# Will this change to a Trainium2 kernel pass its check?

The kernel runs 3 model parts in a row (granite350, mixerl, yuan) on the 8 cores of one Trainium2 chip. It is written with Tile and Bass and kept as a source tree under src/, which a build step joins into one file. The check builds it, runs it in the instruction-level simulator with the race detector on, and compares the outputs with a reference. The source before the change passes.

## The change

~~~diff
--- a/src/order.py
+++ b/src/order.py
@@ -30,7 +30,7 @@
     ("add", 5), ("gate", 6), ("gscale", 6), ("gscale", 7), ("hid", 6), ("gate", 7), ("yscale",), ("hid", 7), ("ygate", 0), ("yrow",), ("ygate", 1),
     ("yact", 0), ("yact", 1), ("yhid", 0), ("ygate", 2), ("yact", 2), ("yhid", 1), ("ygate", 3), ("yact", 3), ("yhid", 2), ("ygate", 4), ("yact", 4),
     ("yhid", 3), ("ygate", 5), ("yact", 5), ("yhid", 4), ("hturn", 6), ("yhid", 5), ("down", 6), ("hturn", 7), ("dsend", 6), ("down", 7),
-    ("dsend", 7), ("ydn", 0, 0), ("ydn", 0, 1), ("ydn", 1, 0), ("ydn", 1, 1), ("add", 6), ("add", 7), ("home", 2), ("yadd", 0, 0), ("show", 0),
-    ("show", 1), ("yadd", 0, 1), ("yadd", 1, 0), ("yadd", 1, 1), ("show", 2), ("show", 3), ("show", 4),
+    ("dsend", 7), ("ydn", 0, 0), ("ydn", 0, 1), ("ydn", 1, 0), ("ydn", 1, 1), ("add", 6), ("add", 7), ("home", 2), ("yadd", 0, 0), ("yhome", 0, 0), ("show", 0),
+    ("show", 1), ("yadd", 0, 1), ("yhome", 0, 1), ("yadd", 1, 0), ("yhome", 1, 0), ("yadd", 1, 1), ("yhome", 1, 1), ("show", 2), ("show", 3), ("show", 4),
 ]
 
--- a/src/outputs.py
+++ b/src/outputs.py
@@ -1,5 +1,4 @@
 from src.common import home
-from src.common.exchange import PIECE
 from src.granite350.plan import OUT
 def kept(k):
     return k.t.g_yall0, k.t.g_yall1, k.t.g_yall2
@@ -12,14 +11,18 @@
         sends += [(left["y1", i], slots(m.m_yall[:, i]), m.m_y[:, i], k.y1_in) for i in range(3)]
     home.send(k, sends)
     return at
+def send_last(k, i, h, at, left):
+    home.send(k, [(left["y2", i, h], (k.t.y_yall0, k.t.y_yall1)[i][:, h], k.t.y_y[:, i, h], k.y2_in[i])])
+    return at
+SENDS = 15
 def show(k, g, at, left):
     inc = k.nc.gpsimd.sem_inc
     if g > 2:
-        k.nc.gpsimd.wait_ge(k.y2_in[g - 3], 2 * PIECE)
+        home.landed(k, [(k.y2_in[g - 3], 2)], SENDS if g == 4 else 0)
         inc(k.shown[f"y_yall{g - 3}"], 1)
         return at
     a, b = OUT[g]
-    home.landed(k, [(k.y0_in[g], b - a), *([(k.y1_in, 3)] if g == 1 else [])], 11 if g == 2 else 0)
+    home.landed(k, [(k.y0_in[g], b - a), *([(k.y1_in, 3)] if g == 1 else [])], 0)
     inc(k.shown[f"g_yall{g}"], 1)
     if g == 1:
         inc(k.shown["m_yall"], 1)
--- a/src/schedule.py
+++ b/src/schedule.py
@@ -4,7 +4,7 @@
 from src.mixerl import channels, finish as mixer_finish, norm, plan as mixer_plan, prepare as mixer_prepare, tokens
 from src.yuan import down, fold, gate, plan as yuan_plan
 STEPS = {
-    "consts": consts.emit, "clear": consts.clear, "home": outputs.send, "show": outputs.show,
+    "consts": consts.emit, "clear": consts.clear, "home": outputs.send, "yhome": outputs.send_last, "show": outputs.show,
     "prepare": prepare.fold, "others": prepare.others, "squares": scales.squares, "scales": scales.scales,
     "turn": front.turn, "project": front.project, "rotate": front.rotate, "split": front.split,
     "peak": attend.peak, "row": attend.row, "score": attend.score, "value": attend.value, "norm": attend.norm, "mix": attend.mix,
--- a/src/yuan/down.py
+++ b/src/yuan/down.py
@@ -1,4 +1,4 @@
-from src.common import banks, exchange, parts, stream
+from src.common import banks, parts, stream
 from src.common.isa import A, P
 from src.yuan.config import BLOCKS
 def down(k, i, h, at, left):
@@ -25,8 +25,7 @@
     (pe, act, dve, pool), bank = parts.collect(k, "y", q, at, left)
     nc.vector.wait_ge(k.pe, pe)
     nc.vector.tensor_tensor(out=m.y_y[:, i, h], in0=k.banks[bank][:, 0:P], in1=m.m_y[:, i], op=A.add).then_inc(k.dve, 1)
-    banks.give(left, bank, (k.dve, dve + 1))
-    nc.gpsimd.wait_ge(k.dve, dve + 1)
-    exchange.gather(k, (m.y_yall0, m.y_yall1)[i][:, h], m.y_y[:, i, h], k.y2_in[i])
+    left["y2", i, h] = (k.dve, dve + 1)
+    banks.give(left, bank, left["y2", i, h])
     return pe, act, dve + 1, pool
 
~~~

## Review

The change moves the last y gather into a home.send step and waits through home.landed. This read asks how src/outputs.py before the change sends, waits and counts.

~~~text
$ cat -n src/outputs.py | sed -n '1,60p'
1	from src.common import home
2	from src.common.exchange import PIECE
3	from src.granite350.plan import OUT
4	def kept(k):
5	    return k.t.g_yall0, k.t.g_yall1, k.t.g_yall2
6	def send(k, g, at, left):
7	    m = k.t
8	    a, b = OUT[g]
9	    slots = lambda x: x.rearrange("p (r d) -> p r d", r=8)
10	    sends = [(left["y0", t], slots(kept(k)[g][:, t - a]), m.g_y[:, t], k.y0_in[g]) for t in range(a, b)]
11	    if g == 1:
12	        sends += [(left["y1", i], slots(m.m_yall[:, i]), m.m_y[:, i], k.y1_in) for i in range(3)]
13	    home.send(k, sends)
14	    return at
15	def show(k, g, at, left):
16	    inc = k.nc.gpsimd.sem_inc
17	    if g > 2:
18	        k.nc.gpsimd.wait_ge(k.y2_in[g - 3], 2 * PIECE)
19	        inc(k.shown[f"y_yall{g - 3}"], 1)
20	        return at
21	    a, b = OUT[g]
22	    home.landed(k, [(k.y0_in[g], b - a), *([(k.y1_in, 3)] if g == 1 else [])], 11 if g == 2 else 0)
23	    inc(k.shown[f"g_yall{g}"], 1)
24	    if g == 1:
25	        inc(k.shown["m_yall"], 1)
26	    return at
27	def store(k, outs):
28	    tiles = lambda out: out.rearrange("(t p) d -> p t d", p=128)
29	    for out, (a, b), x in ((outs[0], OUT[0], kept(k)[0]), (outs[0], OUT[1], kept(k)[1]), (outs[1], (0, 3), k.t.m_yall), (outs[0], OUT[2], kept(k)[2])):
30	        k.nc.sync.dma_start(out=tiles(out)[:, a:b], in_=x[:])
31	    for i, (queue, x) in enumerate(((k.nc.scalar, k.t.y_yall0), (k.nc.sync, k.t.y_yall1))):
32	        queue.dma_start(out=outs[2][i * 128 : i * 128 + 128], in_=x[:].rearrange("p h r d -> p (h r d)"))
~~~

src/outputs.py lines 15 to 26 show the old show step waiting on y2_in with 2 pieces. This read asks what home.send and home.landed in src/common/home.py do, and how they count.

~~~text
$ cat -n src/common/home.py | sed -n '1,60p'
1	from concourse.replica_groups import get_cc_xor_peer_info
2	from src.common.isa import CORES
3	ARMS = 128
4	ENGINES = (16, 16, 16, 16, 8, 8, 8, 8)
5	TOTAL = sum(ENGINES)
6	def send(k, sends):
7	    g = k.nc.gpsimd
8	    for arm in g.switch_core_id(n=ARMS):
9	        rank = arm.logical % CORES
10	        home = get_cc_xor_peer_info(arm.logical, rank)
11	        assert home.peer_dma_mask.bit_count() == ENGINES[rank]
12	        for ready, slots, block, landed in sends:
13	            g.wait_ge(*ready)
14	            g.remote_dma(slots[:, rank], block, landed, k.posted, home.peer_pid, home.peer_routing_id, home.peer_dma_mask)
15	def landed(k, waits, posts):
16	    g = k.nc.gpsimd
17	    for arm in g.switch_core_id(n=ARMS):
18	        rank = arm.logical % CORES
19	        for sem, count in waits if rank == 0 else ():
20	            g.wait_ge(sem, count * TOTAL)
21	        if posts:
22	            g.wait_ge(k.posted, posts * ENGINES[rank])
~~~

src/outputs.py line 2 imports PIECE from src.common.exchange, and the change takes out exchange.gather. This read asks what gather issues, which semaphores it names and how sends are counted in src/common/exchange.py.

~~~text
$ cat -n src/common/exchange.py | sed -n '1,70p'
1	PIECE, CREDIT = 16, 16
2	def gather(k, out, mine, landed, pattern="R p f -> S p R f", **sizes):
3	    sent = k.nc.gpsimd.remote_dma_broadcast_einops(out, mine, remote_sem=landed, local_sem=k.sent, repeat=pattern, sizes=sizes or None)
4	    assert sent.ins.remote_sem_inc() == PIECE
5	    k.sends += 1
6	def scatter(k, out, mine, landed):
7	    sent = k.nc.gpsimd.remote_dma_broadcast_einops(out, mine, remote_sem=landed, local_sem=k.sent, rearrange="R p (S f) -> S p R f")
8	    assert sent.ins.remote_sem_inc() == PIECE
9	    k.sends += 1
10	def credit(k, sem):
11	    given = k.nc.gpsimd.remote_sem_update_broadcast(remote_sem=sem, local_sem=k.told)
12	    assert given.ins.remote_sem_inc() == CREDIT
13	    k.credits += 1
~~~

src/outputs.py waits on y2_in and home.send writes k.posted. This search asks where y2_in, y1_in, y0_in, posted, shown and the y_yall and y_y tiles are set.

~~~text
$ grep -rnE 'y2_in|y1_in|y0_in|posted|shown|y_yall|y_y\b|sends\b|\bARMS\b|ENGINES' src
src/main.py:13:        done = {(sem, 1): [tensors.pop(name)] for name, sem in k.shown.items()}
src/main.py:17:            nc.gpsimd.wait_ge(k.sent, k.sends * exchange.PIECE)
src/outputs.py:10:    sends = [(left["y0", t], slots(kept(k)[g][:, t - a]), m.g_y[:, t], k.y0_in[g]) for t in range(a, b)]
src/outputs.py:12:        sends += [(left["y1", i], slots(m.m_yall[:, i]), m.m_y[:, i], k.y1_in) for i in range(3)]
src/outputs.py:13:    home.send(k, sends)
src/outputs.py:18:        k.nc.gpsimd.wait_ge(k.y2_in[g - 3], 2 * PIECE)
src/outputs.py:19:        inc(k.shown[f"y_yall{g - 3}"], 1)
src/outputs.py:22:    home.landed(k, [(k.y0_in[g], b - a), *([(k.y1_in, 3)] if g == 1 else [])], 11 if g == 2 else 0)
src/outputs.py:23:    inc(k.shown[f"g_yall{g}"], 1)
src/outputs.py:25:        inc(k.shown["m_yall"], 1)
src/outputs.py:31:    for i, (queue, x) in enumerate(((k.nc.scalar, k.t.y_yall0), (k.nc.sync, k.t.y_yall1))):
src/common/kit.py:5:    k = SimpleNamespace(tc=tc, nc=nc, ins=ins, t=arena.open_slab(nc), banks=arena.open_banks(nc), sends=0, credits=0, there={})
src/common/kit.py:7:    k.sent, k.told, k.posted = (nc.alloc_semaphore(n) for n in ("sent", "told", "posted"))
src/common/kit.py:14:    k.y0_in, k.y2_in = ([nc.alloc_semaphore(f"{n}{i}") for i in range(c)] for n, c in (("y0_in", 3), ("y2_in", 2)))
src/common/kit.py:15:    k.y1_in, k.h2_in, k.yt_in = (nc.alloc_semaphore(n) for n in ("y1_in", "h2_in", "yt_in"))
src/common/kit.py:17:    k.shown = {n: tc.alloc_semaphore(f"shown {n}", fresh=True) for n in ("g_yall0", "g_yall1", "g_yall2", "m_yall", "y_yall0", "y_yall1")}
src/common/arena.py:38:YUAN_OUT = {"y_yall0": ((2, 8, 128), BF), "y_yall1": ((2, 8, 128), BF), "y_y": ((2, 2, 128), BF)}
src/common/home.py:3:ARMS = 128
src/common/home.py:4:ENGINES = (16, 16, 16, 16, 8, 8, 8, 8)
src/common/home.py:5:TOTAL = sum(ENGINES)
src/common/home.py:6:def send(k, sends):
src/common/home.py:8:    for arm in g.switch_core_id(n=ARMS):
src/common/home.py:11:        assert home.peer_dma_mask.bit_count() == ENGINES[rank]
src/common/home.py:12:        for ready, slots, block, landed in sends:
src/common/home.py:14:            g.remote_dma(slots[:, rank], block, landed, k.posted, home.peer_pid, home.peer_routing_id, home.peer_dma_mask)
src/common/home.py:17:    for arm in g.switch_core_id(n=ARMS):
src/common/home.py:22:            g.wait_ge(k.posted, posts * ENGINES[rank])
src/common/exchange.py:5:    k.sends += 1
src/common/exchange.py:9:    k.sends += 1
src/granite350/plan.py:2:from src.common.home import ARMS
src/granite350/plan.py:31:    for arm in k.nc.sync.switch_core_id(n=ARMS):
src/yuan/down.py:27:    nc.vector.tensor_tensor(out=m.y_y[:, i, h], in0=k.banks[bank][:, 0:P], in1=m.m_y[:, i], op=A.add).then_inc(k.dve, 1)
src/yuan/down.py:30:    exchange.gather(k, (m.y_yall0, m.y_yall1)[i][:, h], m.y_y[:, i, h], k.y2_in[i])
~~~

src/common/home.py lines 8 to 14 send each block only to the peer at XOR distance rank, and lines 18 to 20 wait only on rank 0, where gather named a broadcast. Hazard one: y_yall0 and y_yall1 may stay unwritten on other ranks before outputs.store reads them. Which tiles does clear write?

~~~text
$ cat -n src/common/consts.py | sed -n '1,60p'
1	from src.common.isa import A
2	FAR = -(2.0**100)
3	def emit(k, at, left):
4	    nc, t = k.nc, k.t
5	    pe, act, dve, pool = at
6	    nc.vector.memset(t.half[:], -0.5).then_inc(k.dve, 1)
7	    nc.vector.memset(t.ones[:], 1.0).then_inc(k.dve, 1)
8	    nc.vector.memset(t.neg[:], FAR).then_inc(k.dve, 1)
9	    nc.vector.wait_ge(k.dve, dve + 2)
10	    nc.vector.tensor_copy(t.onesb[:], t.ones[:]).then_inc(k.dve, 1)
11	    nc.vector.wait_ge(k.dve, dve + 3)
12	    nc.vector.tensor_copy(t.negb[:], t.neg[:]).then_inc(k.dve, 1)
13	    nc.gpsimd.wait_ge(k.dve, dve + 4)
14	    nc.gpsimd.affine_select(out=t.ident[:], in_=t.onesb[:], pattern=[[-1, 128]], compare_op=A.is_equal, fill=0.0, base=0, channel_multiplier=1).then_inc(k.pool, 1)
15	    nc.gpsimd.wait_ge(k.dve, dve + 5)
16	    nc.gpsimd.affine_select(out=t.mask[:], in_=t.negb[:], pattern=[[1, 128]], compare_op=A.is_gt, fill=0.0, base=0, channel_multiplier=-1).then_inc(k.pool, 1)
17	    for h in range(2):
18	        nc.gpsimd.affine_select(out=t.mask_t[:, h], in_=t.negb[:], pattern=[[-1, 128]], compare_op=A.is_gt, fill=0.0, base=0, channel_multiplier=1).then_inc(k.pool, 1)
19	    nc.vector.memset(t.g_k[64:128, :], 0.0).then_inc(k.dve, 1)
20	    nc.vector.memset(t.g_q[64:128], 0.0).then_inc(k.dve, 1)
21	    nc.vector.wait_ge(k.dve, dve + 6)
22	    nc.vector.memset(t.g_k[64:65, :], 1.0).then_inc(k.dve, 1)
23	    nc.vector.memset(t.g_v[:, :, 64:65], 1.0).then_inc(k.dve, 1)
24	    left["ident"], left["masks"], left["operands"] = (k.pool, pool + 1), (k.pool, pool + 4), (k.dve, dve + 9)
25	    return pe, act, dve + 9, pool + 4
26	def clear(k, i, at, left):
27	    k.nc.vector.memset((k.t.g_yall0, k.t.g_yall1, k.t.g_yall2, k.t.m_yall)[i][:], 0.0).then_inc(k.dve, 1)
28	    k.nc.gpsimd.wait_ge(k.dve, at[2] + 1)
29	    return at[0], at[1], at[2] + 1, at[3]
~~~

src/outputs.py lines 31 and 32 read y_yall0 and y_yall1 on every core's queue. This read asks where YUAN_OUT lies in the slab of src/common/arena.py, and who else lies on those bytes.

~~~text
$ cat -n src/common/arena.py | sed -n '1,80p'
1	from types import SimpleNamespace
2	from src.common.isa import BANK, BF, F32, P
3	CONSTS = {
4	    "ident": ((128,), BF), "mask": ((128,), BF), "mask_t": ((2, 128), BF), "ones": ((128,), F32), "neg": ((128,), F32),
5	    "half": ((8,), F32), "onesb": ((128,), BF), "negb": ((128,), BF), "rows": ((128,), BF), "cols": ((45,), F32), "colb": ((16,), BF),
6	}
7	GRANITE_W = {"g_wo": ((8, 128), BF), "g_wgu": ((8, 512), BF), "g_wd": ((2, 1024), BF)}
8	MIXER_W = {"m_wtu": ((3, 512), BF), "m_wtd": ((4, 384), BF), "m_wup": ((8, 512), BF), "m_wdn": ((4, 1024), BF), "m_row": ((3, 128), BF), "m_vec": ((3, 128), BF)}
9	YUAN_W = {"y_w": ((8, 1376), BF), "y_wd": ((6, 2048), BF), "y_stage": ((3, 1376), BF), "y_fold": ((2, 344), F32), "y_dg": ((2, 128), BF)}
10	KEPT = {
11	    "m_bs": ((3, 6), F32), "m_bg": ((3, 8, 6), F32), "g_yall0": ((3, 1024), BF), "g_yall1": ((2, 1024), BF), "g_yall2": ((3, 1024), BF), "m_yall": ((3, 1024), BF),
12	    "g_y": ((8, 128), BF), "m_y": ((3, 128), BF), "g_part": ((3, 1024), BF), "g_parts": ((3, 8, 128), BF),
13	}
14	GRANITE_FRONT = {
15	    "g_x": ((8, 1024), BF), "g_wqkv": ((8, 256), BF), "g_gain": ((8,), BF), "g_ga": ((8,), F32), "g_cs": ((8, 2, 32), BF), "g_rstd": ((8,), F32), "g_xt": ((3, 8, 128), BF), "g_ss": ((8,), F32), "g_csr": ((3, 2, 32), F32), "g_t1": ((3, 2, 32), F32), "g_t2": ((3, 2, 32), F32),
16	    "g_qk": ((3, 192), BF), "g_q": ((8, 2, 128), BF), "g_k": ((1024,), BF), "g_v": ((8, 66), BF), "g_nmx": ((2, 2), F32),
17	    "g_nm": ((2,), BF), "g_p": ((8, 2, 128), BF), "g_rs": ((2,), F32), "g_mixn": ((128,), BF),
18	}
19	GRANITE_FFN = {
20	    "g_xs": ((8, 128), BF), "g_mix": ((8, 128), BF), "g_mixg": ((3, 8, 128), BF), "g_x1n": ((8, 128), F32), "g_x1b": ((2, 128), BF),
21	    "g_junk1": ((8, 128), BF), "g_x1": ((8, 65), F32), "g_x1g": ((3, 8, 65), F32), "g_hr": ((8,), F32), "g_cc": ((8,), F32),
22	    "g_th": ((256,), F32), "g_tmp": ((256,), F32), "g_hid": ((2, 256), BF), "g_hidt": ((2, 128), BF),
23	}
24	JUNK = {"y_w": YUAN_W["y_w"], "g_junk": ((1024,), BF)}
25	MIXER = {
26	    "m_h2g": ((8, 210), F32), "m_h": ((3, 128), F32), "m_hb": ((3, 128), BF), "m_u": ((4, 128), BF), "m_mv": ((3, 2), F32), "m_rs": ((3,), F32), "m_sh": ((3,), F32),
27	    "m_x2": ((3, 128), F32), "m_xb": ((3, 128), BF), "m_h2t": ((210,), F32), "m_hid": ((4, 384), BF), "m_srow": ((512,), BF), "m_bcol": ((4,), F32),
28	    "m_rh": ((2, 3), BF), "m_nm": ((3,), BF), "m_nrow": ((384,), BF), "m_rows": ((384,), F32), "m_junk": ((2, 128), BF), "y_t": ((130,), F32), "y_g": ((8, 130), F32),
29	    "m_parts": ((3, 8, 128), BF),
30	}
31	MIXER_PART = {"m_part": ((3, 1024), BF)}
32	MIXER_PRE = {"m_h2g": MIXER["m_h2g"], "m_pre": ((2, 384), F32)}
33	YUAN = {
34	    "y_hr": ((2,), F32), "y_r": ((2,), F32), "y_rh": ((2, 2), BF), "y_rows": ((256,), F32), "y_gh": ((3, 256), F32), "y_th": ((3, 256), F32),
35	    "y_hid": ((6, 256), BF),
36	}
37	YUAN_PARTS = {"y_part": ((4, 1024), BF), "y_parts": ((4, 8, 128), BF)}
38	YUAN_OUT = {"y_yall0": ((2, 8, 128), BF), "y_yall1": ((2, 8, 128), BF), "y_y": ((2, 2, 128), BF)}
39	LAYOUT = [
40	    ("consts", CONSTS, None), ("granite_w", GRANITE_W, None), ("mixer_w", MIXER_W, None), ("yuan_w", YUAN_W, None), ("kept", KEPT, None),
41	    ("junk", JUNK, "yuan_w"), ("front", GRANITE_FRONT, None), ("ffn", GRANITE_FFN, None), ("mixer", MIXER, "front"), ("mixer_part", MIXER_PART, "front"), ("mixer_pre", MIXER_PRE, "front"), ("yuan", {**MIXER, **YUAN}, "front"), ("yuan_out", YUAN_OUT, "front"),
42	    ("yuan_parts", YUAN_PARTS, "mixer_w"),
43	]
44	SIZE = {BF: 2, F32: 4}
45	def bytes_of(shape, dtype):
46	    n = SIZE[dtype]
47	    for d in shape:
48	        n *= d
49	    return (n + 31) // 32 * 32
50	def offsets():
51	    base, end, out = {}, 0, {}
52	    for region, tensors, on in LAYOUT:
53	        at = base[region] = end if on is None else base[on]
54	        for name, (shape, dtype) in tensors.items():
55	            out[name] = at
56	            at += bytes_of(shape, dtype)
57	        end = max(end, at)
58	    return out, end
59	def slab_of(nc):
60	    return nc.sbuf_tensor("slab", [P, offsets()[1] // 4], F32)
61	def open_slab(nc):
62	    table, size = offsets()
63	    start = nc.sbuf_base - size
64	    assert start % 32 == 0
65	    return SimpleNamespace(
66	        **{name: nc.alloc_sbuf_tensor_at(name, [P, *shape], dtype, offset=start + table[name])
67	           for name, (shape, dtype) in {name: x for _, tensors, _ in LAYOUT for name, x in tensors.items()}.items()})
68	def open_banks(nc):
69	    return [nc.alloc_psum_tensor(f"bank{i}", [P, BANK], F32) for i in range(8)]
~~~

home.send relies on remote_dma under switch_core_id. This search asks where the library defines both.

~~~text
$ grep -rnE 'def (remote_dma|switch_core_id|get_cc_xor_peer_info|remote_dma_broadcast_einops|remote_sem_inc)\b|peer_dma_mask' lib/concourse
(library or docs, not printed)
~~~

src/common/consts.py line 27 clears g_yall0 to g_yall2 and m_yall but names no y_yall tile, so on ranks other than 0 those bytes keep whatever stood there. src/outputs.py lines 27 to 32 store on every core the same way. This search asks how the library or simulator detects reads of unwritten memory or bytes of another tensor.

~~~text
$ grep -rnE 'uninit|unwritten|never written|poison|shadow' lib/concourse
(library or docs, not printed)
~~~

Earlier results showed get_cc_xor_peer_info in lib/concourse/replica_groups.py near line 551. This read asks which peer it names for a core and a distance, and with which engine mask.

~~~text
$ cat -n lib/concourse/replica_groups.py | sed -n '525,600p'
(library or docs, not printed)
~~~

The lines of replica_groups.py show that the peer is the core number XOR the distance, which for distance equal to rank is core 0 of each group of eight. This search asks how the interpreter backs SBUF tensors and what reads raise.

~~~text
$ grep -rnE 'poison|nan_check|isnan|isfinite|require_finite|require_nnan|conflicting|sbuf_arena|arena|initialized|last.?wr|owner of' lib/concourse/bass_interp.py
(library or docs, not printed)
~~~

Whether y_yall0 shares bytes with older tensors in the simulator is open. This search asks where the rule for that stands.

~~~text
$ grep -rnE 'def (arena_eligible|starts_as_poison|largest_mapped_tile_arena_nbytes|alloc_sbuf_tensor_at|maps_poison_pages)|[Uu]ninitialized.?[Rr]ead|tile arena' lib/concourse
(library or docs, not printed)
~~~

The same search pointed to lib/concourse/bass_interp_rust.pyi lines 453 and 465 for the uninitialised read check. This read asks what the check covers: whether DMA reads count, and by tensor or by byte.

~~~text
$ cat -n lib/concourse/bass_interp_rust.pyi | sed -n '425,500p'
(library or docs, not printed)
~~~

The lines of bass_interp_rust.pyi answer the second half of the question: the check tracks the last writer of each byte, and by default a read of unwritten bytes, or of bytes last written through another tensor, raises; those lines do not name DMA reads. The arena question is thereby secondary. Do ranks other than 0 trip that rule when they store y_yall0 and y_yall1?

## Verdict

1. The change replaces the broadcast exchange.gather of y_y (src/yuan/down.py line 30) by home.send, and the y2_in wait by home.landed.
2. Counts: core 0 waits for 2 * 96 on y2_in, TOTAL being 4 * 16 + 4 * 8 = 96, and two sends per i arrive from each core. SENDS is 8 + 3 + 4 = 15, matching OUT, y1 and the four new sends. k.sends falls by itself. No count is likely wrong.
3. Order: home.send waits on left["y2", i, h], the same k.dve count the old wait used, so the source is written and nothing new is likely to block.
4. Riskiest: home.py lines 9 to 14 address the peer at core XOR rank (replica_groups.py), which is core 0 of the eight. On ranks 1 to 7 nothing writes y_yall0 or y_yall1 any more. consts.clear (line 27) writes g_yall0 to g_yall2 and m_yall, not these two. Before, the broadcast filled them on each core.
5. outputs.store lines 31 and 32 still read both tiles on each core. They lie at the front base (arena.py lines 38 to 41), bytes 0 to 8192, shared with m_h2g and m_part. By default the simulator's tracker raises on a read of bytes last written through another tensor or not at all; that it covers DMA reads is likely, not read. Remote-write races on core 0 stay open.

Forecast: bad read.

## The check

~~~text
tile_stack_granite350_mixerl_yuan.py: 38 modules, 1290 lines
E   concourse.bass_interp.WorkerFailure: Worker process crashed during simulation: 2 (exit code 1), 4 (exit code 1), 5 (exit code 1), 6 (exit code 1), 7 (exit code 1), 8 (exit code 1)
E   Worker 2 raised RuntimeError: Attempt to read data for sbuf tensor timed_kernel/y_yall0_194 (id: 107) accessed memory that's potentially conflicting with
E     - timed_kernel/m_part_185 (debug: Some(OpDebugInfo(OpDebugInfoData { op_name: None, tensorizer_id: None, filename: Some("tile_stack_granite350_mixerl_yuan.py"), lineno: Some(1245), bass_funcname: Some("common_arena__open_slab"), kernel_name: Some("test_tile_stack_granite350_mixerl_yuan:timed_kernel"), 
E    [len(self.mem_ids) = 111]
E   caused by RuntimeError: in instruction I-9382: OpDebugInfo(OpDebugInfoData { op_name: None, tensorizer_id: None, filename: Some("tile_stack_granite350_mixerl_yuan.py"), lineno: Some(129), bass_funcname: Some("outputs__store"), kernel_name: Some("test_tile_stack_granite350_mixerl_yuan:timed_kernel"), 
E   (The other workers' errors are in this exception's `raised`, and on stderr.)
1 failed
~~~

## Finding the cause

The run confirmed the stale read: worker 2 read y_yall0 where m_part was last written, in outputs.store. One possible cure is a fill on ranks other than 0 that does not race the remote writes on rank 0. This search asks who counts k.pool and what gpsimd already computes.

~~~text
$ grep -rnE 'k\.pool|gpsimd\.(memset|tensor|iota|affine|partition)|k\.sent|switch_core_id' src
src/main.py:17:            nc.gpsimd.wait_ge(k.sent, k.sends * exchange.PIECE)
src/common/kit.py:6:    k.pe, k.act, k.dve, k.pool = (nc.alloc_semaphore(n) for n in ("pe", "act", "dve", "pool"))
src/common/kit.py:7:    k.sent, k.told, k.posted = (nc.alloc_semaphore(n) for n in ("sent", "told", "posted"))
src/common/home.py:8:    for arm in g.switch_core_id(n=ARMS):
src/common/home.py:17:    for arm in g.switch_core_id(n=ARMS):
src/common/swiglu.py:5:    nc.scalar.wait_ge(k.pool, ready[0])
src/common/swiglu.py:10:    nc.vector.wait_ge(k.pool, ready[1])
src/common/rms.py:5:    g.tensor_scalar(out=out, in0=x, scalar1=eps, scalar2=None, op0=A.add).then_inc(k.pool, 1)
src/common/rms.py:6:    g.wait_ge(k.pool, pool + 1)
src/common/rms.py:7:    g.tensor_tensor(out=out, in0=out, in1=k.t.half[:, 0 : out.shape[1]], op=A.pow).then_inc(k.pool, 1)
src/common/rms.py:18:    k.nc.gpsimd.wait_ge(k.pool, pool)
src/common/rms.py:19:    k.nc.gpsimd.tensor_scalar(out=scale_u, in0=half_r, scalar1=half_r, scalar2=2.0, op0=A.mult, op1=A.mult).then_inc(k.pool, 1)
src/common/consts.py:14:    nc.gpsimd.affine_select(out=t.ident[:], in_=t.onesb[:], pattern=[[-1, 128]], compare_op=A.is_equal, fill=0.0, base=0, channel_multiplier=1).then_inc(k.pool, 1)
src/common/consts.py:16:    nc.gpsimd.affine_select(out=t.mask[:], in_=t.negb[:], pattern=[[1, 128]], compare_op=A.is_gt, fill=0.0, base=0, channel_multiplier=-1).then_inc(k.pool, 1)
src/common/consts.py:18:        nc.gpsimd.affine_select(out=t.mask_t[:, h], in_=t.negb[:], pattern=[[-1, 128]], compare_op=A.is_gt, fill=0.0, base=0, channel_multiplier=1).then_inc(k.pool, 1)
src/common/consts.py:24:    left["ident"], left["masks"], left["operands"] = (k.pool, pool + 1), (k.pool, pool + 4), (k.dve, dve + 9)
src/common/exchange.py:3:    sent = k.nc.gpsimd.remote_dma_broadcast_einops(out, mine, remote_sem=landed, local_sem=k.sent, repeat=pattern, sizes=sizes or None)
src/common/exchange.py:7:    sent = k.nc.gpsimd.remote_dma_broadcast_einops(out, mine, remote_sem=landed, local_sem=k.sent, rearrange="R p (S f) -> S p R f")
src/granite350/front.py:34:    nc.gpsimd.tensor_scalar(out=m.g_csr[:, s], in0=m.g_cs[:, t], scalar1=rstd, scalar2=None, op0=A.mult).then_inc(k.pool, 1)
src/granite350/front.py:35:    left["projected", t], left["scaled tables", t] = (k.pe, pe + 1), (k.pool, pool + 1)
src/granite350/plan.py:31:    for arm in k.nc.sync.switch_core_id(n=ARMS):
src/granite350/scales.py:15:    left["rstd", t] = (k.pool, at[3])
src/mixerl/norm.py:24:    left["centered", i], left["shift", i], left["deviation", i] = (k.dve, dve + 2), (k.dve, dve + 3), (k.pool, pool + 2)
src/mixerl/channels.py:40:    nc.vector.wait_ge(k.pool, pool + 2)
src/yuan/gate.py:8:    nc.vector.wait_ge(k.pool, pool)
src/yuan/fold.py:13:        nc.gpsimd.tensor_scalar(out=m.y_dg[:, q], in0=m.ident[:], scalar1=columns.col(k, "y_g", 8 * q + c), scalar2=None, op0=A.mult).then_inc(k.pool, 1)
src/yuan/fold.py:14:    left["diagonals", c] = (k.pool, pool + 2)
~~~

home.send and home.landed use switch_core_id arms with differing contents. This search asks what the library says an arm may hold.

~~~text
$ grep -rnE 'switch_core_id|another arm|arm may|in an arm|each arm' lib/concourse/bass.py
(library or docs, not printed)
~~~

src/granite350/plan.py was shown to use switch_core_id on the sync engine near line 31. This read asks how its arms are used.

~~~text
$ cat -n src/granite350/plan.py | sed -n '1,50p'
1	from src.common.columns import ROWS
2	from src.common.home import ARMS
3	from src.common.isa import CORES, P
4	ALL, QUADS = ("core_a", "core_b", "hbm"), ("core_a", "core_b")
5	SPEC = {
6	    "granite350_w_q": (None, ALL), "granite350_w_k": (None, QUADS), "granite350_w_v": (None, QUADS), "granite350_w_o": (None, ALL),
7	    "granite350_w_gate": (None, ALL), "granite350_w_up": (None, ALL), "granite350_w_down": (ALL, None), "granite350_g_m": (ALL,),
8	}
9	OUT = [(0, 3), (3, 5), (5, 8)]
10	def sources(k):
11	    g = {n[len("granite350_") :]: v for n, v in k.ins.items() if n.startswith("granite350_")}
12	    return g, lambda name: g[name].rearrange("(c p) n -> p c n", p=P)
13	def tables(k, name, a, b):
14	    return [(name, None, k.t.g_cs[:, a:b, i], sources(k)[1](n)[:, a:b]) for i, n in enumerate(("cos", "sin"))]
15	def loads(k):
16	    m = k.t
17	    g, rows = sources(k)
18	    def x(*tiles):
19	        return [(f"x{t}", None, m.g_x[:, t], g["x"][t * P : t * P + P]) for t in tiles]
20	    def row(to, name):
21	        src = k.ins[name].rearrange("(c p) -> c p", p=P)
22	        return "rows", None, m.rows[ROWS[to] : ROWS[to] + src.shape[0], :], src
23	    yield from x(0)
24	    yield "g_a", None, m.g_gain[:], g["g_a"].rearrange("(p c) -> p c", p=P)
25	    yield from tables(k, "cs0", 0, 3)
26	    for n, a, b in (("w_q", 0, 128), ("w_k", 128, 192), ("w_v", 192, 256)):
27	        yield "w_qkv", None, m.g_wqkv[:, :, a:b], g[n].rearrange("(p c) n -> p c n", p=P)
28	    yield from x(1, 2)
29	    for to, n in (("g_m", "granite350_g_m"), ("b_tu", "mixerl_b_tu0"), ("b_td", "mixerl_b_td0"), ("b_up", "mixerl_b_c0up"), ("y_g", "yuan_g_m"), ("g_c", "mixerl_g_c0"), ("b_c", "mixerl_b_c0")):
30	        yield row(to, n)
31	    for arm in k.nc.sync.switch_core_id(n=ARMS):
32	        core = arm.logical % CORES
33	        yield "xs", None, m.g_xs[:], rows("x")[:, :, core * P : core * P + P]
34	        yield "rows", None, m.rows[ROWS["g_own"] : ROWS["g_own"] + 1, :], k.ins["mixerl_g_c0"].rearrange("(c p) -> c p", p=P)[core : core + 1]
35	    yield "w_o", None, m.g_wo[:], rows("w_o")
36	    yield from x(3)
37	    for n, a in (("w_gate", 0), ("w_up", 256)):
38	        yield "w_gu", None, m.g_wgu[:, :, a : a + 256], rows(n)
39	def later(k):
40	    m = k.t
41	    g, rows = sources(k)
42	    out = tables(k, "cs1", 3, 8)
43	    out += [(f"x{t}", None, m.g_x[:, t], g["x"][t * P : t * P + P]) for t in range(4, 8)]
44	    return out + [("w_d", None, m.g_wd[:, c], rows("w_down")[:, c]) for c in range(2)]
~~~

m_part lies on bytes 0 to 6144 of the front region and is the tensor the message names. This read asks what src/mixerl/finish.py reads, and what orders those reads.

~~~text
$ cat -n src/mixerl/finish.py | sed -n '1,40p'
1	from src.common import banks, exchange, parts, pe as group
2	from src.common.isa import A, BF, F, P
3	def add(k, i, at, left):
4	    nc, m = k.nc, k.t
5	    (pe, act, dve, pool), bank = parts.collect(k, "m", i, at, left)
6	    nc.vector.wait_ge(*left["x2 + b"])
7	    nc.vector.wait_ge(k.pe, pe)
8	    nc.vector.tensor_tensor(out=m.m_y[:, i], in0=k.banks[bank][:, 0:P], in1=m.m_x2[:, i], op=A.add).then_inc(k.dve, 1)
9	    left["y1", i] = (k.dve, dve + 1)
10	    banks.give(left, bank, left["y1", i])
11	    return pe, act, dve + 1, pool
12	def hand_over(k, i, at, left):
13	    nc, m = k.nc, k.t
14	    pe, act, dve, pool = at
15	    bank = banks.take(k, left)
16	    b = k.banks[bank][:].bitcast(BF)[:, 0:P]
17	    nc.tensor.wait_ge(*left["y1", i])
18	    group.turn(nc, b, [m.m_y[:, i]], m.ident).then_inc(k.pe, 1)
19	    nc.scalar.wait_ge(*left["y1", i])
20	    nc.scalar.activation(out=m.m_junk[:, i], in_=m.m_y[:, i], func=F.Square, scale=2.0**-4, accum_out=m.y_t[:, P + i : P + i + 1]).then_inc(k.act, 1)
21	    nc.vector.wait_ge(k.pe, pe + 1)
22	    nc.vector.tensor_copy(m.y_t[:, i * 64 : i * 64 + 64].bitcast(BF), b).then_inc(k.dve, 1)
23	    banks.give(left, bank, (k.dve, dve + 1))
24	    if i == 1:
25	        nc.gpsimd.wait_ge(k.act, act + 1)
26	        nc.gpsimd.wait_ge(k.dve, dve + 1)
27	        exchange.gather(k, m.y_g[:], m.y_t[:], k.yt_in)
28	    return pe + 1, act + 1, dve + 1, pool
~~~

This read asks what lib/concourse/tile.py near line 2655 says of accesses in different arms and whether it binds arms of one engine.

~~~text
$ cat -n lib/concourse/tile.py | sed -n '2610,2685p'
(library or docs, not printed)
~~~

The tile.py lines describe Tile's own SwitchCoreId, while src/common/home.py calls nc.gpsimd.switch_core_id. This search asks whether memset is offered on gpsimd and with which limits.

~~~text
$ grep -rnE 'def memset|gpsimd\.memset\(' lib/concourse
(library or docs, not printed)
~~~

m_h2g and m_pre too lie on the bytes of y_yall0 and y_yall1. This read asks who writes and reads them in src/mixerl/channels.py.

~~~text
$ cat -n src/mixerl/channels.py | sed -n '20,95p'
20	    banks.give(left, pair[1], left["bias column", j])
21	    return pe + 2, act + 1, dve + 1, pool
22	def up(k, j, at, left):
23	    nc, m = k.nc, k.t
24	    bank = left["m_hid in", j] = banks.take(k, left)
25	    b = k.banks[bank][:, 0 : TILES * P]
26	    nc.tensor.wait_ge(k.h2_in, exchange.PIECE)
27	    for r in range(8):
28	        nc.tensor.matmul(b, lhsT=m.m_wup[:, r, j * P : j * P + P], rhs=m.m_h2g[:, r, 0:192].bitcast(BF), start=r == 0, stop=False)
29	    return at
30	def deviations(k, at, left):
31	    nc, m = k.nc, k.t
32	    pe, act, dve, pool = at
33	    nc.vector.wait_ge(k.h2_in, exchange.PIECE)
34	    for i in range(TILES):
35	        nc.vector.bn_aggr(out=m.m_mv[:, i], in_=m.m_h2g[:, :, 192 + 6 * i : 198 + 6 * i]).then_inc(k.dve, 1)
36	    nc.gpsimd.wait_ge(k.dve, dve + 3)
37	    rms.inverse_root(k, at, m.m_mv[:, :, 1], m.m_rs[:], EPS)
38	    nc.vector.wait_ge(k.dve, dve + 3)
39	    nc.vector.tensor_tensor(out=m.m_nm[:], in0=m.m_sh[:], in1=m.m_mv[:, :, 0], op=A.subtract).then_inc(k.dve, 1)
40	    nc.vector.wait_ge(k.pool, pool + 2)
41	    nc.vector.tensor_copy(m.m_rh[:, 0], m.m_rs[:]).then_inc(k.dve, 1)
42	    nc.vector.wait_ge(k.dve, dve + 5)
43	    nc.vector.tensor_tensor(out=m.m_rh[:, 1], in0=m.m_rs[:], in1=m.m_rh[:, 0], op=A.subtract).then_inc(k.dve, 1)
44	    left["m deviations"] = (k.dve, dve + 6)
45	    return pe, act, dve + 6, pool + 2
46	def rows(k, at, left):
47	    nc, m = k.nc, k.t
48	    pe, act, dve, pool = at
49	    pair = [banks.take(k, left) for _ in range(2)]
50	    b = [k.banks[x] for x in pair]
51	    nc.tensor.wait_ge(*left["m deviations"])
52	    for i in range(TILES):
53	        nc.tensor.matmul(b[0][0:1, i * P : i * P + P], lhsT=m.m_nm[:, i : i + 1], rhs=m.ident[:], start=i == 0, stop=i == TILES - 1)
54	    mm = group.spread(nc, b[1], [[m.m_rh[:, q, i : i + 1] for q in range(2)] for i in range(TILES)], m.ident)
55	    mm.then_inc(k.pe, 1)
56	    nc.scalar.wait_ge(k.pe, pe + 1)
57	    nc.scalar.copy(m.m_nrow[0:1, :], b[0][0:1, 0 : TILES * P]).then_inc(k.act, 1)
58	    nc.scalar.copy(m.m_rows[:], b[1][:, 0 : TILES * P]).then_inc(k.act, 1)
59	    left["n row"], left["r rows"] = (k.act, act + 1), (k.act, act + 2)
60	    banks.give(left, pair[0], left["n row"])
61	    banks.give(left, pair[1], left["r rows"])
62	    return pe + 1, act + 2, dve, pool
63	def correct(k, j, at, left):
64	    nc, m = k.nc, k.t
65	    pe, act, dve, pool = at
66	    bank = left["m_hid in", j]
67	    b, pre = k.banks[bank][:, 0 : TILES * P], m.m_pre[:, j % 2]
68	    nc.tensor.wait_ge(*left["s row", j])
69	    nc.tensor.wait_ge(*left["n row"])
70	    nc.tensor.matmul(b, lhsT=m.m_srow[0:1, j * P : j * P + P], rhs=m.m_nrow[0:1, :], start=False, stop=True).then_inc(k.pe, 1)
71	    nc.vector.wait_ge(*left["r rows"])
72	    if j > 1:
73	        nc.vector.wait_ge(*left["hid", j - 2])
74	    nc.vector.wait_ge(k.pe, pe + 1)
75	    nc.vector.tensor_tensor(out=pre, in0=b, in1=m.m_rows[:], op=A.mult).then_inc(k.dve, 1)
76	    nc.scalar.wait_ge(*left["bias column", j])
77	    nc.scalar.wait_ge(k.dve, dve + 1)
78	    nc.scalar.activation(out=m.m_hid[:, j], in_=pre, func=F.Gelu_apprx_tanh, bias=m.m_bcol[:, j : j + 1]).then_inc(k.act, 1)
79	    left["hid", j] = (k.act, act + 1)
80	    banks.give(left, bank, (k.dve, dve + 1))
81	    return pe + 1, act + 1, dve + 1, pool
82	def add_bias(k, at, left):
83	    nc, m = k.nc, k.t
84	    nc.vector.wait_ge(*left["x2"])
85	    nc.vector.tensor_tensor(out=m.m_x2[:], in0=m.m_x2[:], in1=m.m_vec[:, 2:3].broadcast_to([P, TILES, P]), op=A.add).then_inc(k.dve, 1)
86	    left["x2 + b"] = (k.dve, at[2] + 1)
87	    return at[0], at[1], at[2] + 1, at[3]
88	def down(k, i, at, left):
89	    nc, m = k.nc, k.t
90	    pe, act, dve, pool = at
91	    pair = []
92	    stream.wait(k, nc.tensor, "w_dn")
93	    for half in range(2):
94	        b = banks.take(k, left)
95	        pair.append(b)
~~~

The fill would be placed inside arms of the switch in lib/concourse/bass.py near line 2170. This read asks what that function requires of the code in its arms.

~~~text
$ cat -n lib/concourse/bass.py | sed -n '2168,2215p'
(library or docs, not printed)
~~~

bass_primitives_rust.pyi line 458 offers memset, and masks.py uses it on gpsimd with no limit shown. channels.py shows PE and DVE reading m_h2g, DVE writing m_pre and ACT reading it. Does a fill of y_yall0 and y_yall1 in the arms of ranks 1 to 7, after waits on the engines and on k.sent, make those stores valid?

The message names a read of y_yall0 in outputs.store on worker 2, core 1, over bytes last written through m_part. The change replaced the broadcast gather at src/yuan/down.py line 30 by outputs.send_last, whose home.send (src/common/home.py lines 8 to 14) writes only to the peer at core XOR rank, core 0 of the eight. On ranks 1 to 7 nothing writes y_yall0 or y_yall1: consts.clear covers g_yall0 to g_yall2 and m_yall only. Yet outputs.store reads both on every core. They share the front base with m_part, so the tracker raises. The line that set it off is the removal of the gather without a fill. An early fill, as in consts.clear, would not hold, since m_part is written over it later.

~~~diff
--- a/src/common/home.py
+++ b/src/common/home.py
@@ -1,4 +1,5 @@
 from concourse.replica_groups import get_cc_xor_peer_info
+from src.common.exchange import PIECE
 from src.common.isa import CORES
 ARMS = 128
 ENGINES = (16, 16, 16, 16, 8, 8, 8, 8)
@@ -12,6 +13,16 @@
         for ready, slots, block, landed in sends:
             g.wait_ge(*ready)
             g.remote_dma(slots[:, rank], block, landed, k.posted, home.peer_pid, home.peer_routing_id, home.peer_dma_mask)
+def blank(k, tiles, at):
+    g = k.nc.gpsimd
+    for arm in g.switch_core_id(n=ARMS):
+        if arm.logical % CORES:
+            for sem, count in zip((k.pe, k.act, k.dve), at):
+                g.wait_ge(sem, count)
+            g.wait_ge(k.sent, k.sends * PIECE)
+            for x in tiles:
+                g.memset(x[:], 0.0).then_inc(k.pool, 1)
+            g.wait_ge(k.pool, at[3] + len(tiles))
 def landed(k, waits, posts):
     g = k.nc.gpsimd
     for arm in g.switch_core_id(n=ARMS):
--- a/src/outputs.py
+++ b/src/outputs.py
@@ -18,6 +18,8 @@
 def show(k, g, at, left):
     inc = k.nc.gpsimd.sem_inc
     if g > 2:
+        if g == 3:
+            home.blank(k, (k.t.y_yall0, k.t.y_yall1), at)
         home.landed(k, [(k.y2_in[g - 3], 2)], SENDS if g == 4 else 0)
         inc(k.shown[f"y_yall{g - 3}"], 1)
         return at
~~~

The check likely passes: ranks 1 to 7 fill both tiles with zeros on gpsimd after the counts of PE, ACT, DVE and k.sent, and before the shown increments that release the stores. Core 0 takes no fill, so its remote writes are untouched. A complaint about the extra k.pool increments is the likeliest failure.

~~~text
tile_stack_granite350_mixerl_yuan.py: 38 modules, 1303 lines
Relative error of output 0 in the simulator: 1.579e-03
Relative error of output 1 in the simulator: 3.446e-03
Relative error of output 2 in the simulator: 4.530e-03
1 passed
~~~

The fix was run again with one part left out at a time (lines of the changed kernel):
- src/common/home.py:2: needed; without it: E   NameError: name 'PIECE' is not defined
- src/common/home.py:15: needed; without it: 
- src/outputs.py:21: needed; without it: E   concourse.bass_interp.WorkerFailure: Worker process crashed during simulation: 3 (exit code 1), 4 (exit code 1), 5 (exit code 1), 6 (exit code 1), 7 (exit code 1), 8 (exit code 1)

## Why

In the changed kernel, src/yuan/down.py no longer broadcasts y_y with exchange.gather; outputs.send_last sends it through home.send to core 0 of the eight. Nothing then writes y_yall0 or y_yall1 on ranks 1 to 7, yet outputs.store reads both on every core. Worker 2's message names that read of y_yall0 and, as conflicting, m_part, which arena.py also places at the front base. With home.blank filling both tiles on ranks 1 to 7 the check passed; with its call in outputs.show left out, workers crashed again, but the line printed for that run names no tile. The runs do not isolate the waits inside blank.

In these runs, the check passed where each core's y_yall tiles had been written through those tiles after m_part, and failed where ranks 1 to 7 lacked that write.

Read before the verdict: src/outputs.py:1-60, src/common/home.py:1-60, src/common/exchange.py:1-70, src/common/consts.py:1-60, src/common/arena.py:1-80, lib/concourse/replica_groups.py:525-600, lib/concourse/bass_interp_rust.pyi:425-500.
